# Will this change to a Trainium2 kernel pass its check?

The kernel runs 3 model parts in a row (amd135, samvit, qwen05) on the 8 cores of one Trainium2 chip. It is written with Tile and Bass and kept as a source tree under src/, which a build step joins into one file. The check builds it, runs it in the instruction-level simulator with the race detector on, and compares the outputs with a reference. The source before the change passes.

## The change

~~~diff
--- a/src/amd135/finish.py
+++ b/src/amd135/finish.py
@@ -11,5 +11,4 @@
     exchange.wait_credits(k, s.crd, LAYERS)
     exchange.scatter_rows(k, t.xs[:], t.xb[:], s.xa, s.lxa)
     sends.to_rank0(k, lambda r: k.y0_all[:, r], t.xb[:], s.y0a, s.ly0)
-    k.pool.sem_inc(s.go, 1)
 
--- a/src/amd135/gather.py
+++ b/src/amd135/gather.py
@@ -8,7 +8,6 @@
     exchange.gather(k, t.kg, t.kT[:].rearrange("p c n -> p (c n)"), (s.ka0, s.ka1)[r], s.lk)
     k.pool.wait_ge(s.va, r + 1)
     exchange.gather_rows(k, t.vg, t.vA[:].rearrange("p h e -> p (h e)"), (s.vr0, s.vr1)[r], s.lv)
-    k.pool.sem_inc(s.go, 1)
     in_order(k, r)
 def in_order(k, r):
     t, s = k.t, k.s
--- a/src/amd135/mlp.py
+++ b/src/amd135/mlp.py
@@ -39,7 +39,7 @@
     k.pe.wait_ge(s.hid, 4 * r + j + 1)
     if j >= 2:
         k.pe.wait_ge(s.hT2, 4 * r + j - 1)
-    flips(k.pe, t.bank16(6 + j % 2), t.hid[:, j % 2], 0, 4, t.eye[:, 0]).then_inc(s.th, 1)
+    flips(k.pe, t.bank16(6 + j % 2), t.hid[:, j % 2], 0, 4, t.eye[:, 0], 4).then_inc(s.th, 1)
 def product(k, r, j):
     t, s, pe = k.t, k.s, k.pe
     pe.wait_ge(s.hT2, 4 * r + j + 1)
--- a/src/amd135/plan.py
+++ b/src/amd135/plan.py
@@ -1,5 +1,5 @@
 from src.amd135.config import LOADS
-from src.common.stream import chunks
+from src.common.stream import blocks, chunks, rows
 WK, WV, WQ, WO = 0, 6, 12, 18
 def narrow(r, c):
     return LOADS * r + c // 8, 768 * (c % 8)
@@ -8,15 +8,16 @@
 def down(r, c):
     return LOADS * r + 7 + c // 8, 768 * (c % 8)
 def loads(k, r):
-    w = {n: k.ins["amd135_w_" + n][r] for n in ("q", "k", "v", "o", "gate", "up", "down")}
-    yield (0, chunks(w["k"], 0, 6)), (6 * 768, chunks(w["v"], 0, 2))
-    yield (0, chunks(w["v"], 2, 4)), (4 * 768, chunks(w["q"], 0, 4))
-    yield (0, chunks(w["q"], 4, 2)), (2 * 768, chunks(w["o"], 0, 6))
+    w = {n: rows(k.ins["amd135_w_" + n][r], 6) for n in ("q", "k", "v", "gate", "up")}
+    wo, wd = chunks(k.ins["amd135_w_o"][r]), blocks(k.ins["amd135_w_down"][r], 512)
+    yield (0, w["k"]), (6 * 768, w["v"][:, 0:2])
+    yield (0, w["v"][:, 2:6]), (4 * 768, w["q"][:, 0:4])
+    yield (0, w["q"][:, 4:6]), (2 * 768, wo)
     for name in ("gate", "up"):
         for c in (0, 3):
-            yield (0, chunks(w[name], c, 2)), (2 * 2048, chunks(w[name], c + 2, 1))
-    for c in (0, 8):
-        yield (0, chunks(w["down"], c, 4)), (4 * 768, chunks(w["down"], c + 4, 4))
+            yield (0, w[name][:, c : c + 2]), (2 * 2048, w[name][:, c + 2 : c + 3])
+    for j in (0, 2):
+        yield (0, wd[j]), (4 * 768, wd[j + 1])
 def used(s, r):
     return [(s.qkv, 3 * r + 2), (s.qkv, 3 * r + 3), (s.o, r + 1)] + [(s.gu, 8 * r + 8)] * 4 + [(s.dn, r + 1)] * 2
 
--- a/src/amd135/qkv.py
+++ b/src/amd135/qkv.py
@@ -31,6 +31,7 @@
         v.wait_ge(s.qkv, 3 * r + (1, 3)[which])
         if which == 0:
             v.wait_ge(s.cs, r + 1)
+            v.wait_ge(s.hk, 8 * r)
         src = t.pair(bank)[:, 0:768].rearrange("p (h t e) -> p h t e", t=2, e=32)
         cos = t.csr[:, 2 * which].unsqueeze(1)
         sin = t.csr[:, 2 * which + 1].unsqueeze(1).broadcast_to([P, 12, 32])
--- a/src/common/arena.py
+++ b/src/common/arena.py
@@ -20,7 +20,8 @@
     ("ones32", [P], F32, None),
     ("mnew", [14], BF, None),
     ("tabT", [640], F32, None),
-    ("vrow2", [P], BF, None),
+    ("vrow", [P], BF, None),
+    ("gains", [76], BF, None),
     ("x", [768], F32, None),
     ("xb", [768], BF, None),
     ("hT", [6, P], BF, None),
@@ -43,14 +44,15 @@
     ("hidT", [24, P], BF, None),
     ("stat", [16], F32, None),
     ("lnst", [16], F32, None),
+    ("hank32", [6, 352], BF, "@rb"),
     ("xs", [768], BF, "@qr"),
     ("kp", [2, 768], BF, "@kt"),
     ("vp", [2, 780], BF, "@kt+3072"),
     ("kn", [4, 1024], BF, "@kg"),
     ("kpos", [4, 8, P], BF, "@vg"),
-    ("xq", [768], BF, "@kr"),
-    ("pgh", [8, 14], BF, "@rb"),
-    ("pgx", [8, 14], F32, "@rb+256"),
+    ("xq", [896], BF, "@ra"),
+    ("pgh", [8, 14], BF, "@rb+256"),
+    ("pgx", [8, 14], F32, "@rb+512"),
     ("yq", [8, 112], F32, "@kt"),
     ("qx", [7, 2], F32, "@pT"),
     ("qa", [7, 2], F32, "@pT+64"),
@@ -82,7 +84,6 @@
     ("tabA", [384], F32, "@hidT"),
     ("tabB", [512], F32, "@hidT+1536"),
     ("tq", [1], F32, "@hidT+3584"),
-    ("vrow", [P], BF, "@hidT+3648"),
     ("cs2", [2, 32], BF, "@hidT+3904"),
     ("knock", [16], BF, "@hidT+4096"),
     ("knocks", [8, 16], BF, "@hidT+4160"),
--- a/src/common/consts.py
+++ b/src/common/consts.py
@@ -1,12 +1,16 @@
 import numpy as np
 from concourse import bass
 from src.common.kinds import ALU, BF, CORES, F32, NEG, P
-VECS = [
-    ("samvit_g_a", 24, 6), ("samvit_b_a", 30, 6), ("samvit_g_m", 36, 6), ("samvit_b_m", 42, 6), ("samvit_b_q", 48, 6),
-    ("samvit_b_k", 54, 6), ("qwen05_g_a", 60, 7), ("qwen05_g_m", 67, 7), ("qwen05_b_q", 74, 7), ("qwen05_b_k", 81, 1),
-    ("qwen05_b_v", 82, 1),
+GAINS = [
+    ("samvit_g_a", 24, 6), ("samvit_b_a", 30, 6), ("samvit_g_m", 36, 6), ("samvit_b_m", 42, 6), ("qwen05_g_a", 60, 7),
+    ("qwen05_g_m", 67, 7),
 ]
-COS, NVEC = 83, 85
+CHUNKED = [
+    ("samvit_b_q", 48, 0, 6), ("samvit_b_k", 54, 6, 6), ("qwen05_b_q", 74, 12, 7), ("qwen05_b_k", 81, 19, 1),
+    ("qwen05_b_v", 82, 20, 1),
+]
+TURNS, NROWS = 21, 23
+NVEC = 85
 BROWS = [("samvit_b_v", 0, 1), ("samvit_b_o", 1, 1), ("samvit_b_up", 2, 4), ("samvit_b_down", 6, 1)]
 def token(i, core):
     return 128 * (i // 16) + 16 * core + i % 16
@@ -31,13 +35,13 @@
     nc.sync.dma_start(t.xb[:], x[nc.sync.partition_id()])
     nc.scalar.dma_start(t.tabA[:], a[:, :])
     for i, name in enumerate(("amd135_g_a", "amd135_g_m")):
-        nc.scalar.dma_start(t.vrow[12 * i : 12 * i + 12, :], ins[name][:, :].rearrange("l (n p) -> (l n) p", p=P))
+        out = t.gains[:, 12 * i : 12 * i + 12].rearrange("p (l c) -> p l c", l=2)
+        nc.scalar.dma_start(out, ins[name][:, :].rearrange("l (p c) -> p l c", c=6))
 def build(k):
     nc, t = k.nc, k.t
     v = nc.vector
     v.tensor_copy(t.eye[:], t.tabA[:].rearrange("p (n f) -> p n f", n=3))
-    nc.tensor.transpose(t.bank16(7)[:, 0:24], t.vrow[0:24, :], t.eye[0:24, 0, 0:24])
-    v.tensor_copy(t.vecs[:, 0:24], t.bank16(7)[:, 0:24])
+    v.tensor_copy(t.vecs[:, 0:24], t.gains[:, 0:24])
     v.tensor_copy(t.x[:], t.xb[:])
     nc.gpsimd.memset(t.stat[:, 15:16], -0.5)
     nc.gpsimd.memset(t.vA[:], 1.0)
@@ -48,9 +52,10 @@
     nc.gpsimd.memset(t.brow[:], 0.0)
 def load_turns(k):
     t, s, ins = k.t, k.s, k.ins
-    for eng, j, name in ((k.act, 0, "amd135_cos"), (k.sp, 1, "amd135_sin")):
+    me = k.sp.partition_id()
+    for j, name in enumerate(("amd135_cos", "amd135_sin")):
         turn = ins[name][:, :].rearrange("(j r i) f -> r j i f", r=CORES, i=16)
-        eng.dma_start(t.cs2[:, j], turn[eng.partition_id()]).then_inc(s.lt, 16)
+        k.sp.dma_start(t.cs2[:, j], turn[me]).then_inc(s.lt, 16)
     k.act.dma_start(t.tq[:], k.tab_rows[k.act.partition_id()]).then_inc(s.lm, 16)
     k.act.dma_start(t.tabB[:], k.tab_keys[:, :].broadcast_to([P, 512])).then_inc(s.lm, 16)
 def build_turns(k):
@@ -69,33 +74,50 @@
     k.pe.wait_ge(s.ct, 3)
 def load_later(k):
     t, s, ins, sp = k.t, k.s, k.ins, k.sp
-    for name, col, n in VECS:
-        sp.dma_start(t.vrow2[col - 24 : col - 24 + n, :], ins[name][:].rearrange("(n p) -> n p", p=P)).then_inc(s.lc, 16)
+    for name, col, n in GAINS:
+        sp.dma_start(t.gains[:, col : col + n], ins[name][:].rearrange("(p c) -> p c", c=n)).then_inc(s.lc, 16)
+    for name, _, row, n in CHUNKED:
+        sp.dma_start(t.vrow[row : row + n, :], ins[name][:].rearrange("(n p) -> n p", p=P)).then_inc(s.lc, 16)
     for i, name in enumerate(("qwen05_cos", "qwen05_sin")):
         src = bass.AP(tensor=ins[name][:, :].tensor, offset=0, ap=[[32, 1], [0, 4], [1, 32]])
-        dst = t.vrow2[COS - 24 + i : COS - 23 + i, :].rearrange("p (n e) -> p n e", n=4)
+        dst = t.vrow[TURNS + i : TURNS + i + 1, :].rearrange("p (n e) -> p n e", n=4)
         sp.dma_start(dst, src).then_inc(s.lc, 16)
     sp.dma_start(t.tabT[:], k.tab_turn[:, :]).then_inc(s.lc, 16)
     for name, row, n in BROWS:
         sp.dma_start(t.brow[row : row + n, :], ins[name][:].rearrange("(n f) -> n f", f=768)).then_inc(s.lb, 16)
-    parity = sp.partition_id() % 2
-    bias = ins["samvit_pos_bias"][:, :]
+def load_bias(k):
+    t, s = k.t, k.s
+    parity = k.sp.partition_id() % 2
+    bias = k.ins["samvit_pos_bias"][:, :]
     for a in range(2):
-        src = bass.AP(tensor=bias.tensor, offset=2047 * a + 896 - 128 * parity, ap=[[1, P], [4094, 6], [1, 256]])
-        sp.dma_start(t.hank[:, a], src).then_inc(s.lb, 16)
+        if a:
+            k.sp.wait_ge(s.hk, 4)
+        src = bass.AP(tensor=bias.tensor, offset=2047 * a + 896 - 128 * parity, ap=[[1, 32], [4094, 6], [1, 352]])
+        k.sp.dma_start(t.hank32[0:32], src).then_inc(s.lh, 16)
+def spread_bias(k):
+    t, s = k.t, k.s
+    k.pool.wait_ge(s.kl, 6)
+    for a in range(2):
+        k.pool.wait_ge(s.lh, 16 * a + 16)
+        for i in range(4):
+            out = t.hank[32 * i : 32 * i + 32, a]
+            k.pool.tensor_copy(out, t.hank32[0:32, :, 32 * i : 32 * i + 256]).then_inc(s.hk, 1)
+            k.pool.wait_ge(s.hk, 4 * a + i + 1)
 def build_later(k):
     t, s, v = k.t, k.s, k.dve
-    k.pe.wait_ge(s.lc, 16 * (len(VECS) + 3))
-    columns = t.bank16(7)[:, 0 : NVEC - 24]
+    k.pe.wait_ge(s.lc, 16 * 14)
+    columns = t.bank16(7)[:, 0:NROWS]
     k.pe.wait_ge(s.qt, 2)
-    k.pe.transpose(columns, t.vrow2[0 : NVEC - 24, :], t.eye[0 : NVEC - 24, 0, 0 : NVEC - 24]).then_inc(s.lv2, 1)
+    k.pe.transpose(columns, t.vrow[0:NROWS, :], t.eye[0:NROWS, 0, 0:NROWS]).then_inc(s.lv2, 1)
     v.wait_ge(s.lv2, 1)
-    v.tensor_copy(t.vecs[:, 24:NVEC], columns).then_inc(s.lv2, 1)
+    v.tensor_copy(t.vecs[:, 24:48], t.gains[:, 24:48])
+    v.tensor_copy(t.vecs[:, 60:74], t.gains[:, 60:74])
+    v.tensor_scalar(t.vecs[:, 48:54], columns[:, 0:6], 0.125, None, ALU.mult)
+    v.tensor_copy(t.vecs[:, 54:60], columns[:, 6:12])
+    v.tensor_copy(t.vecs[:, 74:NVEC], columns[:, 12:NROWS]).then_inc(s.lv2, 1)
     v.tensor_copy(t.turn[:], t.tabT[:].rearrange("p (n f) -> p n f", n=5))
     own = t.eye[:, 1, 0:2].unsqueeze(1).broadcast_to([P, 7, 2])
     v.tensor_scalar(t.mnew[:].rearrange("p (g b) -> p g b", b=2), own, -NEG, NEG, ALU.mult, ALU.add)
-    v.wait_ge(s.lv2, 2)
-    v.tensor_scalar(t.vecs[:, 48:54], t.vecs[:, 48:54], 0.125, None, ALU.mult).then_inc(s.lv2, 1)
     k.pe.wait_ge(s.lv2, 2)
 def gain(k, col):
     return lambda c0, c1: k.t.vecs[:, col + c0 : col + c1].unsqueeze(2).broadcast_to([P, c1 - c0, P])
--- a/src/common/norm.py
+++ b/src/common/norm.py
@@ -22,7 +22,7 @@
     t, s = k.t, k.s
     k.pe.wait_ge(s.xb, n + 1)
     for half in range(2):
-        flips(k.pe, t.bank16(6 + half), t.xb, 3 * half, 3, t.eye[:, 0]).then_inc(s.tp, 1)
+        flips(k.pe, t.bank16(6 + half), t.xb, 3 * half, 3, t.eye[:, 0], 6).then_inc(s.tp, 1)
 def layer(k, n, i, need, gain, bias, eps):
     t, s, v = k.t, k.s, k.dve
     v.wait_ge(s.x, need)
--- a/src/common/pe.py
+++ b/src/common/pe.py
@@ -1,12 +1,16 @@
 def wide(pe, dst, lhsT, rhs, start, stop):
     pe.matmul(dst[:, 0:512], lhsT, rhs[:, 0:512], start=start, stop=stop)
     return pe.matmul(dst[:, 512:768], lhsT, rhs[:, 512:768], start=start, stop=stop)
-def flips(pe, bank16, src, first, count, eye):
+def flips(pe, bank16, src, first, count, eye, step=None):
     last = None
     for i in range(count):
-        c = 128 * (first + i)
-        last = pe.transpose(bank16[:, 128 * i : 128 * i + 128], src[:, c : c + 128], eye)
+        c = first + i
+        cols = src[:, 128 * c : 128 * c + 128] if step is None else src[:, c : c + 127 * step + 1 : step]
+        last = pe.transpose(bank16[:, 128 * i : 128 * i + 128], cols, eye)
     return last
+def warm(k, bank, count):
+    for _ in range(count):
+        k.pe.matmul(k.t.bank(bank)[:, 0:384], k.t.eye[:, 0], k.t.eye[:].rearrange("p n f -> p (n f)"), start=True, stop=True)
 def add(pe, out, lhsT, rhs, start=False, stop=False):
     return pe.matmul(out, lhsT, rhs, start=start, stop=stop, skip_group_check=True)
 
--- a/src/common/sends.py
+++ b/src/common/sends.py
@@ -16,5 +16,7 @@
         if rank(arm) == 0:
             for target in range(CORES):
                 rows = src[4 * target : 4 * target + 4]
-                k.pool.remote_dma(dst, rows, remote_sem=arrived, local_sem=left, **route(arm, target, 1))
+                for i, part in enumerate((slice(0, 768), slice(0, 128))):
+                    out = dst[:, 768 * i : 768 * i + part.stop]
+                    k.pool.remote_dma(out, rows[:, part], remote_sem=arrived, local_sem=left, **route(arm, target, 1, i))
 
--- a/src/common/signals.py
+++ b/src/common/signals.py
@@ -6,7 +6,7 @@
 gu sg hid th hT2 dn
 xa lxa y0a ly0 y1a ly1
 pk lpk pv lpv bn
-lc lb lv2 lt lm ct go
+lc lb lh hk lv2 lt lm ct
 kn ck cka ckv hq lhq
 qp qa qd qg pga pgb lpg y2a ly2
 ea ev ep eg es sy
--- a/src/common/stream.py
+++ b/src/common/stream.py
@@ -10,8 +10,12 @@
         rows, width = src.shape[1], src.shape[2]
         dst = k.t.ring[: src.shape[0], n % RING, at : at + rows * width].rearrange("p (r w) -> p r w", r=rows)
         k.sp.dma_start(dst, src).then_inc(k.s.ld[n % RING], 16)
-def chunks(matrix, first, count):
-    return matrix.rearrange("(c p) w -> p c w", p=128)[:, first : first + count]
+def rows(matrix, count):
+    return matrix.rearrange("(p c) w -> p c w", c=count)
+def blocks(matrix, n):
+    return matrix.rearrange("(j p c) w -> j p c w", p=128, c=n // 128)
+def chunks(matrix):
+    return matrix.rearrange("(c p) w -> p c w", p=128)
 def row(k, n, at, width):
     return k.t.ring[:, n % RING, at : at + width]
 
--- a/src/qwen05/begin.py
+++ b/src/qwen05/begin.py
@@ -1,12 +1,11 @@
 from src.qwen05.config import CHUNKS
 def emit(k):
     t, s = k.t, k.s
-    k.pe.wait_ge(s.hq, 1)
-    out = t.bank(0)[:, 0:12].rearrange("p (c b) -> p c b", b=2)
-    for c in range(6):
-        last = k.pe.matmul(out[:, c], t.xq[0:4, 128 * c : 128 * c + 128], t.eye[0:4, 0, 1:4:2], start=True, stop=True)
+    k.pe.wait_ge(s.hq, 2)
+    out = t.bank(0)[:, 0:14].rearrange("p (c b) -> p c b", b=2)
+    for c in range(CHUNKS):
+        last = k.pe.matmul(out[:, c], t.xq[0:4, c : c + 890 : 7], t.eye[0:4, 0, 1:4:2], start=True, stop=True)
     last.then_inc(s.qp, 1)
     k.dve.wait_ge(s.qp, 1)
-    k.dve.tensor_copy(t.qx[:, 6], out[:, 0])
-    k.dve.tensor_copy(t.qx[:, 0:6], out).then_inc(s.qd, 1)
+    k.dve.tensor_copy(t.qx[:], out).then_inc(s.qd, 1)
 
--- a/src/qwen05/finish.py
+++ b/src/qwen05/finish.py
@@ -16,5 +16,6 @@
         last = k.pe.transpose(t.bank16(7)[0:16, 128 * c : 128 * c + 128], t.yb[:, c], t.eye[:, 0])
     last.then_inc(s.qp, 1)
     v.wait_ge(s.qp, 13)
-    v.tensor_copy(t.yo[0:16, :], t.bank16(7)[0:16, 0:896]).then_inc(s.qd, 1)
+    src = t.bank16(7)[0:16, 0:896].rearrange("t (c p) -> t c p", c=CHUNKS)
+    v.tensor_copy(t.yo[0:16, :].rearrange("t (p c) -> t c p", c=CHUNKS), src).then_inc(s.qd, 1)
 
--- a/src/qwen05/mlp.py
+++ b/src/qwen05/mlp.py
@@ -32,7 +32,7 @@
         out = t.bank(6)[:, 16 * m : 16 * m + 16]
         for j, (_, hn) in enumerate(BLOCKS):
             n, first = at("down", j)
-            lhsT = k.t.ring[0:hn, n % 10, first + 128 * m : first + 128 * m + 128]
+            lhsT = k.t.ring[0:hn, n % 10, first + m : first + m + 890 : 7]
             last = pe.matmul(out, lhsT, t.hq[0:hn, 16 * j : 16 * j + 16], start=j == 0, stop=j == 4)
     last.then_inc(s.qp, 1)
     k.dve.wait_ge(s.qp, 12)
--- a/src/qwen05/out.py
+++ b/src/qwen05/out.py
@@ -10,7 +10,7 @@
     for m in range(CHUNKS):
         for c in range(CHUNKS):
             n, first = at("o", c)
-            last = pe.matmul(out[:, m], row(k, n, first + 128 * m, 128), t.qo[:, c], start=c == 0, stop=c == CHUNKS - 1)
+            last = pe.matmul(out[:, m], row(k, n, first + m, 890)[:, ::7], t.qo[:, c], start=c == 0, stop=c == CHUNKS - 1)
     last.then_inc(s.qp, 1)
     k.dve.wait_ge(s.qp, 9)
     k.dve.tensor_tensor(t.px[:], t.qx[:], out, ALU.add).then_inc(s.qd, 1)
--- a/src/qwen05/plan.py
+++ b/src/qwen05/plan.py
@@ -1,4 +1,4 @@
-from src.common.stream import chunks
+from src.common.stream import chunks, rows
 from src.qwen05.config import FIRST_LOAD
 def at(name, c):
     if name == "q":
@@ -10,13 +10,14 @@
 def cache(bk, j):
     return FIRST_LOAD + 6, 1024 * bk + 64 * j
 def loads(k):
-    w = {n: k.ins["qwen05_w_" + n][:, :] for n in ("q", "k", "v", "o", "gate", "up", "down")}
+    w = {n: rows(k.ins["qwen05_w_" + n][:, :], 7) for n in ("q", "k", "v", "gate", "up")}
+    wo, wd = chunks(k.ins["qwen05_w_o"][:, :]), k.ins["qwen05_w_down"]
     past = k.ins["qwen05_v_past"][:, :, :, :].rearrange("b k (p j) e -> p (b k) (j e)", p=128)
-    yield (0, chunks(w["q"], 0, 3)), (3 * 896, chunks(w["q"], 3, 2))
-    yield (0, chunks(w["q"], 5, 2)), (2 * 896, chunks(w["o"], 0, 4))
-    yield (0, chunks(w["o"], 4, 3)), (3 * 896, chunks(w["k"], 0, 7))
-    yield (0, chunks(w["v"], 0, 7)), (7 * 128, chunks(w["gate"], 0, 7))
-    yield (0, chunks(w["up"], 0, 4)), (4 * 608, chunks(w["up"], 4, 3))
-    yield (0, chunks(w["down"][0:512], 0, 4)), (4 * 896, w["down"][512:608].unsqueeze(1))
+    yield (0, w["q"][:, 0:3]), (3 * 896, w["q"][:, 3:5])
+    yield (0, w["q"][:, 5:7]), (2 * 896, wo[:, 0:4])
+    yield (0, wo[:, 4:7]), (3 * 896, w["k"])
+    yield (0, w["v"]), (7 * 128, w["gate"])
+    yield (0, w["up"][:, 0:4]), (4 * 608, w["up"][:, 4:7])
+    yield (0, chunks(wd[0:512, :])), (4 * 896, wd[512:608, :].unsqueeze(1))
     yield (0, past[:, 0:2]), (2 * 1024, past[:, 2:4])
 
--- a/src/samvit/finish.py
+++ b/src/samvit/finish.py
@@ -12,6 +12,6 @@
 def hand_over(k):
     t, s = k.t, k.s
     k.pool.wait_ge(s.x, X0 + 2)
-    sends.deal(k, t.xq[0:4, :], t.xb[:], s.hq, s.lhq)
+    sends.deal(k, t.xq[0:4], t.xb[:], s.hq, s.lhq)
     sends.to_rank0(k, lambda r: k.y1_all[:, r], t.xb[:], s.y1a, s.ly1)
 
--- a/src/samvit/mlp.py
+++ b/src/samvit/mlp.py
@@ -33,7 +33,7 @@
     k.pe.wait_ge(s.hid, HID0 + j + 1)
     if j >= 2:
         k.pe.wait_ge(s.hT2, HID0 + j - 1)
-    flips(k.pe, t.bank16(6 + j % 2), t.hid[:, j % 2], 0, 6, t.eye[:, 0]).then_inc(s.th, 1)
+    flips(k.pe, t.bank16(6 + j % 2), t.hid[:, j % 2], 0, 6, t.eye[:, 0], 6).then_inc(s.th, 1)
 def product(k, j):
     t, s, pe = k.t, k.s, k.pe
     if j == 0:
--- a/src/samvit/plan.py
+++ b/src/samvit/plan.py
@@ -1,4 +1,4 @@
-from src.common.stream import chunks
+from src.common.stream import blocks, chunks, rows
 from src.samvit.config import FIRST_LOAD
 WK, WV, WQ, WO = 0, 6, 12, 18
 def narrow(c):
@@ -8,15 +8,16 @@
 def down(c):
     return FIRST_LOAD + 6 + c // 8, 768 * (c % 8)
 def loads(k):
-    w = {n: k.ins["samvit_w_" + n] for n in ("q", "k", "v", "o", "up", "down")}
-    w = {n: a[:, :] for n, a in w.items()}
-    yield (0, chunks(w["k"], 0, 6)), (6 * 768, chunks(w["v"], 0, 2))
-    yield (0, chunks(w["v"], 2, 4)), (4 * 768, chunks(w["q"], 0, 4))
-    yield (0, chunks(w["q"], 4, 2)), (2 * 768, chunks(w["o"], 0, 6))
+    w = {n: rows(k.ins["samvit_w_" + n][:, :], 6) for n in ("q", "k", "v", "up")}
+    wo, wd = chunks(k.ins["samvit_w_o"][:, :]), blocks(k.ins["samvit_w_down"][:, :], 768)
+    yield (0, w["k"]), (6 * 768, w["v"][:, 0:2])
+    yield (0, w["v"][:, 2:6]), (4 * 768, w["q"][:, 0:4])
+    yield (0, w["q"][:, 4:6]), (2 * 768, wo)
     for c in (0, 2, 4):
-        yield (0, chunks(w["up"], c, 1)), (3072, chunks(w["up"], c + 1, 1))
-    for c in (0, 8, 16):
-        yield (0, chunks(w["down"], c, 4)), (4 * 768, chunks(w["down"], c + 4, 4))
+        yield (0, w["up"][:, c : c + 1]), (3072, w["up"][:, c + 1 : c + 2])
+    yield (0, wd[0]), (6 * 768, wd[1][:, 0:2])
+    yield (0, wd[1][:, 2:6]), (4 * 768, wd[2][:, 0:4])
+    yield (0, wd[2][:, 4:6]), (2 * 768, wd[3])
 def used(s):
     return [(s.qkv, 8), (s.qkv, 9), (s.o, 3)] + [(s.gu, 20)] * 3 + [(s.dn, 3)] * 3
 
--- a/src/samvit/qkv.py
+++ b/src/samvit/qkv.py
@@ -8,7 +8,7 @@
     k.pe.wait_ge(k.s.ld[n % 10], 32 * (n // 10 + 1))
 def products(k):
     t, s, pe = k.t, k.s, k.pe
-    pe.wait_ge(s.lb, 96)
+    pe.wait_ge(s.lb, 64)
     pe.wait_ge(s.ht, 2 * NORM + 2)
     arrive(k, WK)
     turned(k, 0, WK).then_inc(s.qkv, 1)
--- a/src/samvit/swap.py
+++ b/src/samvit/swap.py
@@ -6,5 +6,4 @@
     sends.to_pair(k, t.kp, t.kT[:].rearrange("p c n -> p (c n)"), s.pk, s.lpk)
     k.pool.wait_ge(s.va, ROUND + 1)
     sends.to_pair(k, t.vp, t.vA[:].rearrange("p h e -> p (h e)"), s.pv, s.lpv)
-    k.pool.sem_inc(s.go, 1)
 
--- a/src/schedule.py
+++ b/src/schedule.py
@@ -22,7 +22,7 @@
 from src.samvit import qkv as sam_qkv
 from src.samvit import swap
 AMD135 = """ring kg vg kt eye mask maskw vecs cs csr x xb hT ra rb kr qr kT vA qT mE mL mT pT rs4 mix mixT sg hid hidT stat
-xs brow hank turn mnew tabT vrow2 cs2 tq tabB kn"""
+xs brow hank turn mnew tabT vrow gains hank32 cs2 tq tabB kn"""
 SAMVIT = "ring eye vecs brow hank x xb hT kT vA qT mE mT pT rs4 mix mixT hid hidT stat lnst xs kp vp kn kpos xq"
 QWEN05 = """ring eye vecs turn ones ones32 mnew stat kpos xq pgh pgx yq qx qa qs qm qh qk qc qg qn vt ma mb mc nm d28 qw qwn rq qo
 ph px sq hq yp ys yb yo"""
@@ -38,10 +38,12 @@
     for r in range(LAYERS):
         n, loads = LOADS * r, list(plan.loads(k, r))
         stream.fill_all(k, n, loads[0:3], used[n:])
-        k.sp.wait_ge(s.go, r + 1)
+        k.sp.wait_ge(s.lv, 16 * r + 16)
         stream.fill_all(k, n + 3, loads[3:], used[n + 3 :])
         if r == 0:
             consts.load_later(k)
+            k.sp.wait_ge(s.qt, 1)
+            consts.load_bias(k)
     k.sp.wait_ge(s.pvd, 24)
     cache.load(k)
     n = sam_config.FIRST_LOAD
@@ -50,9 +52,9 @@
     s = k.s
     used, n = plan.used(s, 1)[2:] + sam_plan.used(s), sam_config.FIRST_LOAD + 3
     loads = list(sam_plan.loads(k))[3:]
-    k.sp.wait_ge(s.go, 3)
+    k.sp.wait_ge(s.lxa, 16)
     stream.fill_all(k, n, loads[0:3], used)
-    k.sp.wait_ge(s.go, 4)
+    k.sp.wait_ge(s.lpv, 16)
     stream.fill_all(k, n + 3, loads[3:], used[3:])
     stream.fill_all(k, q_config.FIRST_LOAD, q_plan.loads(k), used[6:])
 def amd135(k):
@@ -70,6 +72,8 @@
             qkv.leave(k, r)
             (consts.build_masks, consts.build_later)[r](k)
             gather.keys_and_values(k, r)
+            if r == 0:
+                consts.spread_bias(k)
             attend.emit(k, r)
             weight = lambda c, r=r: stream.row(k, *plan.narrow(r, plan.WO + c), 768)
             out.product(k, r, 0, weight)
@@ -138,7 +142,7 @@
             k.pool.wait_ge(sem, n)
         for arm in k.pool.switch_core_id(n=128):
             if arm.logical % 8 == 0:
-                k.pool.wait_ge(s.lhq, 8)
+                k.pool.wait_ge(s.lhq, 16)
         k.close((s.qp, 13), (s.qa, 3), (s.qd, 28))
 def run(k):
     nc = k.nc
~~~

## Review

The change moves tiles in the arena, reorders weight rows, and adds the semaphores lh and hk. First question: where does src/schedule.py place the loads and the tile lists of the three phases?

~~~text
$ cat -n src/schedule.py | sed -n '20,99p'
20	from src.samvit import mlp as sam_mlp
21	from src.samvit import plan as sam_plan
22	from src.samvit import qkv as sam_qkv
23	from src.samvit import swap
24	AMD135 = """ring kg vg kt eye mask maskw vecs cs csr x xb hT ra rb kr qr kT vA qT mE mL mT pT rs4 mix mixT sg hid hidT stat
25	xs brow hank turn mnew tabT vrow2 cs2 tq tabB kn"""
26	SAMVIT = "ring eye vecs brow hank x xb hT kT vA qT mE mT pT rs4 mix mixT hid hidT stat lnst xs kp vp kn kpos xq"
27	QWEN05 = """ring eye vecs turn ones ones32 mnew stat kpos xq pgh pgx yq qx qa qs qm qh qk qc qg qn vt ma mb mc nm d28 qw qwn rq qo
28	ph px sq hq yp ys yb yo"""
29	def first_meeting(k):
30	    t, nc = k.t, k.nc
31	    nc.gpsimd.memset(t.knock[:], 0.0)
32	    with k.tc.collective(replica_groups=[list(range(CORES))], shared_outs=[t.knocks[:]], sems=1) as cc:
33	        inc = cc.remote_dma_broadcast_einops(t.knocks[:], t.knock[:], remote_sem=cc.sems[0], repeat="R p f -> S p R f")
34	        cc.wait_inc(cc.sems[0], inc, acquire=[t.knocks[:]], block_collective=True)
35	def feed(k):
36	    s = k.s
37	    used = [None] * RING + plan.used(s, 0) + plan.used(s, 1)
38	    for r in range(LAYERS):
39	        n, loads = LOADS * r, list(plan.loads(k, r))
40	        stream.fill_all(k, n, loads[0:3], used[n:])
41	        k.sp.wait_ge(s.go, r + 1)
42	        stream.fill_all(k, n + 3, loads[3:], used[n + 3 :])
43	        if r == 0:
44	            consts.load_later(k)
45	    k.sp.wait_ge(s.pvd, 24)
46	    cache.load(k)
47	    n = sam_config.FIRST_LOAD
48	    stream.fill_all(k, n, list(sam_plan.loads(k))[0:3], used[n:])
49	def feed_more(k):
50	    s = k.s
51	    used, n = plan.used(s, 1)[2:] + sam_plan.used(s), sam_config.FIRST_LOAD + 3
52	    loads = list(sam_plan.loads(k))[3:]
53	    k.sp.wait_ge(s.go, 3)
54	    stream.fill_all(k, n, loads[0:3], used)
55	    k.sp.wait_ge(s.go, 4)
56	    stream.fill_all(k, n + 3, loads[3:], used[3:])
57	    stream.fill_all(k, q_config.FIRST_LOAD, q_plan.loads(k), used[6:])
58	def amd135(k):
59	    s = k.s
60	    tensors = k.used(AMD135) + [k.y0_all[:, :, :]]
61	    with k.tc.tile_critical(done=k.ended(tensors, (s.ep, s.ea, s.ev, s.eg, s.es))):
62	        consts.load_turns(k)
63	        feed(k)
64	        for r in range(LAYERS):
65	            norm.rms(k, 2 * r, 2 * r, consts.gain(k, 6 * r), EPS)
66	            if r == 0:
67	                consts.build_turns(k)
68	            qkv.products(k, r)
69	            qkv.turns(k, r)
70	            qkv.leave(k, r)
71	            (consts.build_masks, consts.build_later)[r](k)
72	            gather.keys_and_values(k, r)
73	            attend.emit(k, r)
74	            weight = lambda c, r=r: stream.row(k, *plan.narrow(r, plan.WO + c), 768)
75	            out.product(k, r, 0, weight)
76	            out.turn(k, r, 1)
77	            out.turned(k, r, 1)
78	            out.product(k, r, 1, weight)
79	            out.residual(k, r)
80	            gather.release(k, r)
81	            norm.rms(k, 2 * r + 1, 2 * r + 1, consts.gain(k, 12 + 6 * r), EPS)
82	            mlp.emit(k, r)
83	            finish.residual(k, r, r == LAYERS - 1)
84	        finish.hand_over(k, 2 * LAYERS)
85	        for sem in (s.lk, s.lv, s.crl):
86	            k.pool.wait_ge(sem, 16 * LAYERS)
87	        k.pool.wait_ge(s.lxa, 16)
88	        k.pool.wait_ge(s.ly0, 4)
89	        k.close((s.dn, LAYERS), (s.hT2, 8), (s.x, 4))
90	def samvit(k):
91	    s = k.s
92	    tensors = k.used(SAMVIT) + [k.y1_all[:, :, :]]
93	    with k.tc.tile_critical(done=k.ended(tensors, (s.ep, s.ea, s.ev, s.eg, s.es))):
94	        feed_more(k)
95	        sam_finish.begin(k)
96	        norm.layer(k, sam_config.NORM, 0, sam_config.X0, sam_config.G_A, sam_config.B_A, sam_config.EPS)
97	        sam_qkv.products(k)
98	        sam_qkv.leave(k)
99	        swap.keys_and_values(k)
~~~

src/schedule.py line 62 puts load_turns first in amd135, and the tile lists are at lines 24 to 28; vrow was in none of them. Next question: where does src/common/arena.py place ra, rb, kt, pT and the moved tiles, and with which sizes?

~~~text
$ cat -n src/common/arena.py | sed -n '1,80p'
1	from concourse import mybir
2	from src.common.kinds import BF, F32, P
3	BYTES = {BF: 2, F32: 4}
4	RING, SLOT = 10, 6144
5	ROWS = [
6	    ("ring", [RING, SLOT], BF, None),
7	    ("kg", [8, 768], BF, None),
8	    ("vg", [8, 780], BF, None),
9	    ("kt", [6, 1024], BF, None),
10	    ("eye", [3, P], BF, None),
11	    ("mask", [8, 64], BF, None),
12	    ("maskw", [2, P], BF, None),
13	    ("vecs", [96], F32, None),
14	    ("brow", [768], BF, None),
15	    ("cs", [4, 32], F32, None),
16	    ("csr", [4, 32], F32, None),
17	    ("hank", [2, 6, 256], BF, None),
18	    ("turn", [5, P], BF, None),
19	    ("ones", [P], BF, None),
20	    ("ones32", [P], F32, None),
21	    ("mnew", [14], BF, None),
22	    ("tabT", [640], F32, None),
23	    ("vrow2", [P], BF, None),
24	    ("x", [768], F32, None),
25	    ("xb", [768], BF, None),
26	    ("hT", [6, P], BF, None),
27	    ("ra", [768], BF, None),
28	    ("rb", [768], BF, None),
29	    ("kr", [768], BF, None),
30	    ("qr", [768], BF, None),
31	    ("kT", [6, P], BF, None),
32	    ("vA", [12, 65], BF, None),
33	    ("qT", [6, P], BF, None),
34	    ("mE", [2, 6], BF, None),
35	    ("mL", [6], BF, None),
36	    ("mT", [3, P], BF, None),
37	    ("pT", [4, 2, 512], BF, None),
38	    ("rs4", [3, 4], F32, None),
39	    ("mix", [768], BF, None),
40	    ("mixT", [6, P], BF, None),
41	    ("sg", [2, 512], BF, "@pT"),
42	    ("hid", [2, 768], BF, "@pT+4096"),
43	    ("hidT", [24, P], BF, None),
44	    ("stat", [16], F32, None),
45	    ("lnst", [16], F32, None),
46	    ("xs", [768], BF, "@qr"),
47	    ("kp", [2, 768], BF, "@kt"),
48	    ("vp", [2, 780], BF, "@kt+3072"),
49	    ("kn", [4, 1024], BF, "@kg"),
50	    ("kpos", [4, 8, P], BF, "@vg"),
51	    ("xq", [768], BF, "@kr"),
52	    ("pgh", [8, 14], BF, "@rb"),
53	    ("pgx", [8, 14], F32, "@rb+256"),
54	    ("yq", [8, 112], F32, "@kt"),
55	    ("qx", [7, 2], F32, "@pT"),
56	    ("qa", [7, 2], F32, "@pT+64"),
57	    ("qs", [7, 2], F32, "@pT+128"),
58	    ("qm", [8], F32, "@pT+192"),
59	    ("qh", [7, 2], BF, "@pT+256"),
60	    ("qk", [9, 2], BF, "@pT+320"),
61	    ("qc", [30], F32, "@pT+384"),
62	    ("qg", [14, 2], BF, "@pT+512"),
63	    ("qn", [2], BF, "@pT+576"),
64	    ("vt", [P], BF, "@pT+640"),
65	    ("ma", [28], F32, "@pT+896"),
66	    ("mb", [28], F32, "@pT+1024"),
67	    ("mc", [28], BF, "@pT+1152"),
68	    ("nm", [1], F32, "@pT+1216"),
69	    ("d28", [28], BF, "@pT+1280"),
70	    ("qw", [2, 224], BF, "@pT+1344"),
71	    ("qwn", [2, 14], BF, "@pT+2240"),
72	    ("rq", [28], F32, "@pT+2304"),
73	    ("qo", [7, 2], BF, "@pT+2432"),
74	    ("ph", [7, 2], BF, "@pT+2496"),
75	    ("px", [7, 2], F32, "@pT+2560"),
76	    ("sq", [80], BF, "@pT+2624"),
77	    ("hq", [80], BF, "@pT+2816"),
78	    ("yp", [112], F32, "@pT+3008"),
79	    ("ys", [112], F32, "@pT+3456"),
80	    ("yb", [7, 16], BF, "@pT+3904"),
~~~

Placement is known: vrow and the new tile gains replace vrow2; hank32 (6*352*2 = 4224 bytes at rb) covers rb, kr and 1152 bytes of qr; xq (1792 bytes at ra) covers ra and 256 bytes of rb, where pgh would start. The hazards are hank32 against rb, kr, qr and xs, xq against ra and rb, and the order of the vrow and gains writes. Which lines touch these tiles?

~~~text
$ grep -rnE 't\.(ra|rb|kr|qr|xs|xq|pgh|pgx|hank|vrow2?|gains|xa)\b' src
src/qwen05/mlp.py:16:                last = pe.matmul(out, row(k, n, first + h0, hn), t.pgh[:, :, 2 * c : 2 * c + 2], start=c == 0, stop=c == CHUNKS - 1)
src/qwen05/finish.py:11:    x = t.pgx[:].rearrange("p r (c b) -> p c r b", b=2)
src/qwen05/begin.py:7:        last = k.pe.matmul(out[:, c], t.xq[0:4, 128 * c : 128 * c + 128], t.eye[0:4, 0, 1:4:2], start=True, stop=True)
src/qwen05/out.py:20:    exchange.gather(k, t.pgh, t.ph[:].rearrange("p c b -> p (c b)"), s.pga, s.lpg)
src/qwen05/out.py:21:    exchange.gather(k, t.pgx, t.px[:].rearrange("p c b -> p (c b)"), s.pgb, s.lpg)
src/samvit/finish.py:7:    k.dve.tensor_copy(t.x[:], t.xs[:]).then_inc(s.x, 1)
src/samvit/finish.py:15:    sends.deal(k, t.xq[0:4, :], t.xb[:], s.hq, s.lhq)
src/samvit/attend.py:14:        add(k.pe, banks[a], t.eye[:, 2], t.hank[:, a, 2 * g : 2 * g + 2], stop=True).then_inc(s.mx, 1)
src/samvit/attend.py:52:                key_bias = t.hank[:, a, 2 * g + hd, 128 * u : 128 * u + 128]
src/common/norm.py:6:    k.act.activation(t.ra[:], t.x[:], ACT.Square, scale=768.0**-0.5, accum_out=t.stat[:, 0:1]).then_inc(s.ss, 1)
src/common/consts.py:34:        nc.scalar.dma_start(t.vrow[12 * i : 12 * i + 12, :], ins[name][:, :].rearrange("l (n p) -> (l n) p", p=P))
src/common/consts.py:39:    nc.tensor.transpose(t.bank16(7)[:, 0:24], t.vrow[0:24, :], t.eye[0:24, 0, 0:24])
src/common/consts.py:73:        sp.dma_start(t.vrow2[col - 24 : col - 24 + n, :], ins[name][:].rearrange("(n p) -> n p", p=P)).then_inc(s.lc, 16)
src/common/consts.py:76:        dst = t.vrow2[COS - 24 + i : COS - 23 + i, :].rearrange("p (n e) -> p n e", n=4)
src/common/consts.py:85:        sp.dma_start(t.hank[:, a], src).then_inc(s.lb, 16)
src/common/consts.py:91:    k.pe.transpose(columns, t.vrow2[0 : NVEC - 24, :], t.eye[0 : NVEC - 24, 0, 0 : NVEC - 24]).then_inc(s.lv2, 1)
src/amd135/finish.py:12:    exchange.scatter_rows(k, t.xs[:], t.xb[:], s.xa, s.lxa)
src/amd135/qkv.py:24:    src = (t.kr, t.qr)[which]
src/amd135/qkv.py:30:    for which, (bank, out) in enumerate(((0, t.kr), (2, t.qr))):
src/amd135/qkv.py:37:        b = t.rb[:].rearrange("p (h t e) -> p h t e", t=2, e=32)
src/amd135/qkv.py:38:        a = t.ra[:].rearrange("p (h t e) -> p h t e", t=2, e=32)
src/amd135/qkv.py:43:        v.tensor_tensor(out[:], t.ra[:], t.rb[:], ALU.add).then_inc(s.kr, 1)
~~~

For the wait hazards, the question is who waits on or increments go, lb, lc, lt, lv, lxa, lpv, lhq, hq, qt, kl and lv2.

~~~text
$ grep -rnE 's\.(go|lb|lc|lt|lxa|lpv|lhq|hq|qt|kl|lv2|lv|ct|cs)\b' src
src/qwen05/begin.py:4:    k.pe.wait_ge(s.hq, 1)
src/samvit/swap.py:8:    sends.to_pair(k, t.vp, t.vA[:].rearrange("p h e -> p (h e)"), s.pv, s.lpv)
src/samvit/swap.py:9:    k.pool.sem_inc(s.go, 1)
src/samvit/finish.py:15:    sends.deal(k, t.xq[0:4, :], t.xb[:], s.hq, s.lhq)
src/samvit/attend.py:74:    k.pe.wait_ge(s.qt, ROUND + 1)
src/samvit/qkv.py:11:    pe.wait_ge(s.lb, 96)
src/samvit/qkv.py:42:    k.dve.scalar_tensor_tensor(t.qT[:], rows(2), 0.125, over(B_Q8), ALU.mult, ALU.add).then_inc(s.qt, 1)
src/schedule.py:41:        k.sp.wait_ge(s.go, r + 1)
src/schedule.py:53:    k.sp.wait_ge(s.go, 3)
src/schedule.py:55:    k.sp.wait_ge(s.go, 4)
src/schedule.py:85:        for sem in (s.lk, s.lv, s.crl):
src/schedule.py:87:        k.pool.wait_ge(s.lxa, 16)
src/schedule.py:113:        for sem, n in ((s.lpk, 16), (s.lpv, 16), (s.ly1, 4)):
src/schedule.py:141:                k.pool.wait_ge(s.lhq, 8)
src/common/consts.py:53:        eng.dma_start(t.cs2[:, j], turn[eng.partition_id()]).then_inc(s.lt, 16)
src/common/consts.py:58:    v.wait_ge(s.lt, 32)
src/common/consts.py:60:    v.tensor_scalar(t.cs[:, 2:4], t.cs2[:], 0.125, None, ALU.mult).then_inc(s.ct, 1)
src/common/consts.py:61:    v.wait_ge(s.ct, 1)
src/common/consts.py:65:    v.tensor_scalar(t.mask[:], t.tabB[:].rearrange("p (r i) -> p r i", r=8), t.tq[:], NEG, ALU.is_gt, ALU.mult).then_inc(s.ct, 1)
src/common/consts.py:66:    v.wait_ge(s.ct, 2)
src/common/consts.py:68:    v.tensor_copy(t.maskw[:].rearrange("p u (r i) -> p u r i", r=8), rows).then_inc(s.ct, 1)
src/common/consts.py:69:    k.pe.wait_ge(s.ct, 3)
src/common/consts.py:73:        sp.dma_start(t.vrow2[col - 24 : col - 24 + n, :], ins[name][:].rearrange("(n p) -> n p", p=P)).then_inc(s.lc, 16)
src/common/consts.py:77:        sp.dma_start(dst, src).then_inc(s.lc, 16)
src/common/consts.py:78:    sp.dma_start(t.tabT[:], k.tab_turn[:, :]).then_inc(s.lc, 16)
src/common/consts.py:80:        sp.dma_start(t.brow[row : row + n, :], ins[name][:].rearrange("(n f) -> n f", f=768)).then_inc(s.lb, 16)
src/common/consts.py:85:        sp.dma_start(t.hank[:, a], src).then_inc(s.lb, 16)
src/common/consts.py:88:    k.pe.wait_ge(s.lc, 16 * (len(VECS) + 3))
src/common/consts.py:90:    k.pe.wait_ge(s.qt, 2)
src/common/consts.py:91:    k.pe.transpose(columns, t.vrow2[0 : NVEC - 24, :], t.eye[0 : NVEC - 24, 0, 0 : NVEC - 24]).then_inc(s.lv2, 1)
src/common/consts.py:92:    v.wait_ge(s.lv2, 1)
src/common/consts.py:93:    v.tensor_copy(t.vecs[:, 24:NVEC], columns).then_inc(s.lv2, 1)
src/common/consts.py:97:    v.wait_ge(s.lv2, 2)
src/common/consts.py:98:    v.tensor_scalar(t.vecs[:, 48:54], t.vecs[:, 48:54], 0.125, None, ALU.mult).then_inc(s.lv2, 1)
src/common/consts.py:99:    k.pe.wait_ge(s.lv2, 2)
src/amd135/columns.py:10:        pe.wait_ge(s.kl, 6 * r + 2 * g + 2)
src/amd135/finish.py:12:    exchange.scatter_rows(k, t.xs[:], t.xb[:], s.xa, s.lxa)
src/amd135/finish.py:14:    k.pool.sem_inc(s.go, 1)
src/amd135/attend.py:10:    k.pe.wait_ge(s.qt, r + 1)
src/amd135/qkv.py:29:    v.tensor_scalar(t.csr[:], t.cs[:], t.stat[:, 1:2], None, ALU.mult).then_inc(s.cs, 1)
(46 lines in all)
~~~

The greps listed the users: src/amd135/qkv.py lines 24 to 43 write ra, rb, kr and qr, and src/common/norm.py line 6 writes ra. What orders kr and qr against s.qt in src/amd135/qkv.py?

~~~text
$ cat -n src/amd135/qkv.py | sed -n '1,60p'
1	from src.amd135.plan import WK, WQ, WV, narrow
2	from src.common.kinds import ACT, ALU, P
3	from src.common.pe import flips, wide
4	from src.common.stream import row
5	def products(k, r):
6	    t, s, pe = k.t, k.s, k.pe
7	    ready = -1
8	    for i, first in enumerate((WK, WV, WQ)):
9	        for c in range(6):
10	            if i == 0 and c in (0, 3):
11	                pe.wait_ge(s.ht, 4 * r + (1 if c == 0 else 2))
12	            n, at = narrow(r, first + c)
13	            if n > ready:
14	                pe.wait_ge(s.ld[n % 10], 32 * (n // 10 + 1))
15	                ready = n
16	            last = wide(pe, t.pair(i), t.hT[:, c], row(k, n, at, 768), c == 0, c == 5)
17	        last.then_inc(s.qkv, 1)
18	        if i == 1:
19	            keys_side(k, r, 0)
20	    keys_side(k, r, 1)
21	def keys_side(k, r, which):
22	    t, s = k.t, k.s
23	    k.pe.wait_ge(s.kr, 2 * r + which + 1)
24	    src = (t.kr, t.qr)[which]
25	    flips(k.pe, t.bank16(6 + which), src, 0, 6, t.eye[:, 0]).then_inc(s.tk, 1)
26	def turns(k, r):
27	    t, s, v = k.t, k.s, k.dve
28	    v.wait_ge(s.rs, 2 * r + 1)
29	    v.tensor_scalar(t.csr[:], t.cs[:], t.stat[:, 1:2], None, ALU.mult).then_inc(s.cs, 1)
30	    for which, (bank, out) in enumerate(((0, t.kr), (2, t.qr))):
31	        v.wait_ge(s.qkv, 3 * r + (1, 3)[which])
32	        if which == 0:
33	            v.wait_ge(s.cs, r + 1)
34	        src = t.pair(bank)[:, 0:768].rearrange("p (h t e) -> p h t e", t=2, e=32)
35	        cos = t.csr[:, 2 * which].unsqueeze(1)
36	        sin = t.csr[:, 2 * which + 1].unsqueeze(1).broadcast_to([P, 12, 32])
37	        b = t.rb[:].rearrange("p (h t e) -> p h t e", t=2, e=32)
38	        a = t.ra[:].rearrange("p (h t e) -> p h t e", t=2, e=32)
39	        v.tensor_tensor(a, src, cos.unsqueeze(1).broadcast_to([P, 12, 2, 32]), ALU.mult)
40	        v.scalar_tensor_tensor(b[:, :, 0], src[:, :, 1], -1.0, sin, ALU.mult, ALU.mult)
41	        v.tensor_tensor(b[:, :, 1], src[:, :, 0], sin, ALU.mult).then_inc(s.rp, 1)
42	        v.wait_ge(s.rp, 2 * r + which + 1)
43	        v.tensor_tensor(out[:], t.ra[:], t.rb[:], ALU.add).then_inc(s.kr, 1)
44	def leave(k, r):
45	    t, s, a = k.t, k.s, k.act
46	    a.wait_ge(s.qkv, 3 * r + 2)
47	    a.wait_ge(s.rs, 2 * r + 1)
48	    if r:
49	        a.wait_ge(s.lv, 16 * r)
50	    src = t.pair(1)[:, 0:768].rearrange("p (h e) -> p h e", e=64)
51	    a.activation(t.vA[:, :, 0:64], src, ACT.Copy, scale=t.stat[:, 1:2]).then_inc(s.va, 1)
52	    a.wait_ge(s.tk, 2 * r + 1)
53	    if r:
54	        a.wait_ge(s.lk, 16 * r)
55	    a.copy(t.kT[:].rearrange("p c n -> p (c n)"), t.bank16(6)[:, 0:768]).then_inc(s.kt, 1)
56	    a.wait_ge(s.tk, 2 * r + 2)
57	    a.copy(t.qT[:].rearrange("p c n -> p (c n)"), t.bank16(7)[:, 0:768]).then_inc(s.qt, 1)
~~~

For the same hazards and for the permuted transposes: which tiles and semaphores does src/common/norm.py use, and in which order?

~~~text
$ cat -n src/common/norm.py | sed -n '1,60p'
1	from src.common.kinds import ACT, ALU
2	from src.common.pe import flips
3	def rms(k, n, need, gains, eps):
4	    t, s = k.t, k.s
5	    k.act.wait_ge(s.x, need)
6	    k.act.activation(t.ra[:], t.x[:], ACT.Square, scale=768.0**-0.5, accum_out=t.stat[:, 0:1]).then_inc(s.ss, 1)
7	    k.dve.wait_ge(s.x, need)
8	    k.dve.tensor_copy(t.xb[:], t.x[:]).then_inc(s.xb, 1)
9	    turn(k, n)
10	    for half in range(2):
11	        k.dve.wait_ge(s.tp, 2 * n + half + 1)
12	        src = t.bank16(6 + half)[:, 0:384].rearrange("p (c n) -> p c n", c=3)
13	        k.dve.tensor_tensor(t.hT[:, 3 * half : 3 * half + 3], src, gains(3 * half, 3 * half + 3), ALU.mult).then_inc(s.ht, 1)
14	    root(k, n, eps)
15	def root(k, n, eps):
16	    t, s = k.t, k.s
17	    k.pool.wait_ge(s.ss, n + 1)
18	    k.pool.tensor_scalar(t.stat[:, 2:3], t.stat[:, 0:1], eps, None, ALU.add).then_inc(s.st3, 1)
19	    k.pool.wait_ge(s.st3, n + 1)
20	    k.pool.tensor_tensor(t.stat[:, 1:2], t.stat[:, 2:3], t.stat[:, 15:16], ALU.pow).then_inc(s.rs, 1)
21	def turn(k, n):
22	    t, s = k.t, k.s
23	    k.pe.wait_ge(s.xb, n + 1)
24	    for half in range(2):
25	        flips(k.pe, t.bank16(6 + half), t.xb, 3 * half, 3, t.eye[:, 0]).then_inc(s.tp, 1)
26	def layer(k, n, i, need, gain, bias, eps):
27	    t, s, v = k.t, k.s, k.dve
28	    v.wait_ge(s.x, need)
29	    st = t.lnst
30	    for half in range(2):
31	        last = v.bn_stats(st[:, 6 * half : 6 * half + 6], t.x[:, 384 * half : 384 * half + 384])
32	    last.then_inc(s.bn, 1)
33	    v.wait_ge(s.bn, 2 * i + 1)
34	    v.bn_aggr(st[:, 12:14], st[:, 0:12]).then_inc(s.bn, 1)
35	    k.pool.wait_ge(s.bn, 2 * i + 2)
36	    k.pool.tensor_scalar(st[:, 14:15], st[:, 13:14], eps, None, ALU.add).then_inc(s.st3, 1)
37	    k.pool.wait_ge(s.st3, n + 1)
38	    k.pool.tensor_tensor(st[:, 15:16], st[:, 14:15], t.stat[:, 15:16], ALU.pow).then_inc(s.rs, 1)
39	    v.wait_ge(s.rs, n + 1)
40	    v.tensor_scalar(t.xb[:], t.x[:], st[:, 12:13], st[:, 15:16], ALU.subtract, ALU.mult).then_inc(s.xb, 1)
41	    turn(k, n)
42	    for c in range(6):
43	        if c % 3 == 0:
44	            v.wait_ge(s.tp, 2 * n + c // 3 + 1)
45	        src = t.bank16(6 + c // 3)[:, 128 * (c % 3) :][:, 0:128]
46	        g, b = t.vecs[:, gain + c : gain + c + 1], t.vecs[:, bias + c : bias + c + 1]
47	        last = v.tensor_scalar(t.hT[:, c], src, g, b, ALU.mult, ALU.add)
48	        if c % 3 == 2:
49	            last.then_inc(s.ht, 1)
~~~

For the ordering of vrow, gains, tabT and the masks: what stands in src/common/consts.py from the initial loads to build_turns?

~~~text
$ cat -n src/common/consts.py | sed -n '10,88p'
10	BROWS = [("samvit_b_v", 0, 1), ("samvit_b_o", 1, 1), ("samvit_b_up", 2, 4), ("samvit_b_down", 6, 1)]
11	def token(i, core):
12	    return 128 * (i // 16) + 16 * core + i % 16
13	def tables(nc):
14	    p = np.arange(P)
15	    eye = np.eye(P, dtype=np.float32)
16	    stack = (p[:, None] % 64 == p[None, :]).astype(np.float32)
17	    a = nc.inline_tensor(np.concatenate([eye, stack, eye[::-1]], axis=1), name="tab_eye")
18	    keys = np.array([token(i, c) for c in range(CORES) for i in range(64)], np.float32)
19	    b = nc.inline_tensor(keys[None, :], name="tab_keys")
20	    e = p % 64
21	    turned, sign = (e + 32) % 64, np.where(e < 32, -1.0, 1.0)
22	    picks = [(e, 1.0), (64 + e, 1.0), (turned, sign), (64 + turned, sign), (p - e + turned, sign)]
23	    d = nc.inline_tensor(np.concatenate([(p[:, None] == q) * f for q, f in picks], axis=1).astype(np.float32), name="tab_turn")
24	    rows = np.array([[[token(i % 64, c)] for i in range(P)] for c in range(CORES)], np.float32)
25	    c = nc.inline_tensor(rows, name="tab_rows")
26	    return a, b, c, d
27	def load(k):
28	    nc, t, ins = k.nc, k.t, k.ins
29	    a, k.tab_keys, k.tab_rows, k.tab_turn = tables(nc)
30	    x = ins["amd135_x"][:, :].rearrange("(j r i) f -> r j i f", r=CORES, i=16)
31	    nc.sync.dma_start(t.xb[:], x[nc.sync.partition_id()])
32	    nc.scalar.dma_start(t.tabA[:], a[:, :])
33	    for i, name in enumerate(("amd135_g_a", "amd135_g_m")):
34	        nc.scalar.dma_start(t.vrow[12 * i : 12 * i + 12, :], ins[name][:, :].rearrange("l (n p) -> (l n) p", p=P))
35	def build(k):
36	    nc, t = k.nc, k.t
37	    v = nc.vector
38	    v.tensor_copy(t.eye[:], t.tabA[:].rearrange("p (n f) -> p n f", n=3))
39	    nc.tensor.transpose(t.bank16(7)[:, 0:24], t.vrow[0:24, :], t.eye[0:24, 0, 0:24])
40	    v.tensor_copy(t.vecs[:, 0:24], t.bank16(7)[:, 0:24])
41	    v.tensor_copy(t.x[:], t.xb[:])
42	    nc.gpsimd.memset(t.stat[:, 15:16], -0.5)
43	    nc.gpsimd.memset(t.vA[:], 1.0)
44	    nc.gpsimd.memset(t.mT[:], 0.0)
45	    nc.gpsimd.memset(t.pT[:, 1], 0.0)
46	    nc.gpsimd.memset(t.ones[:], 1.0)
47	    nc.gpsimd.memset(t.ones32[:], 1.0)
48	    nc.gpsimd.memset(t.brow[:], 0.0)
49	def load_turns(k):
50	    t, s, ins = k.t, k.s, k.ins
51	    for eng, j, name in ((k.act, 0, "amd135_cos"), (k.sp, 1, "amd135_sin")):
52	        turn = ins[name][:, :].rearrange("(j r i) f -> r j i f", r=CORES, i=16)
53	        eng.dma_start(t.cs2[:, j], turn[eng.partition_id()]).then_inc(s.lt, 16)
54	    k.act.dma_start(t.tq[:], k.tab_rows[k.act.partition_id()]).then_inc(s.lm, 16)
55	    k.act.dma_start(t.tabB[:], k.tab_keys[:, :].broadcast_to([P, 512])).then_inc(s.lm, 16)
56	def build_turns(k):
57	    t, s, v = k.t, k.s, k.dve
58	    v.wait_ge(s.lt, 32)
59	    v.tensor_copy(t.cs[:, 0:2], t.cs2[:])
60	    v.tensor_scalar(t.cs[:, 2:4], t.cs2[:], 0.125, None, ALU.mult).then_inc(s.ct, 1)
61	    v.wait_ge(s.ct, 1)
62	def build_masks(k):
63	    t, s, v = k.t, k.s, k.dve
64	    v.wait_ge(s.lm, 32)
65	    v.tensor_scalar(t.mask[:], t.tabB[:].rearrange("p (r i) -> p r i", r=8), t.tq[:], NEG, ALU.is_gt, ALU.mult).then_inc(s.ct, 1)
66	    v.wait_ge(s.ct, 2)
67	    rows = t.mask[:, :, 0:32].rearrange("p r (u i) -> p u r i", u=2)
68	    v.tensor_copy(t.maskw[:].rearrange("p u (r i) -> p u r i", r=8), rows).then_inc(s.ct, 1)
69	    k.pe.wait_ge(s.ct, 3)
70	def load_later(k):
71	    t, s, ins, sp = k.t, k.s, k.ins, k.sp
72	    for name, col, n in VECS:
73	        sp.dma_start(t.vrow2[col - 24 : col - 24 + n, :], ins[name][:].rearrange("(n p) -> n p", p=P)).then_inc(s.lc, 16)
74	    for i, name in enumerate(("qwen05_cos", "qwen05_sin")):
75	        src = bass.AP(tensor=ins[name][:, :].tensor, offset=0, ap=[[32, 1], [0, 4], [1, 32]])
76	        dst = t.vrow2[COS - 24 + i : COS - 23 + i, :].rearrange("p (n e) -> p n e", n=4)
77	        sp.dma_start(dst, src).then_inc(s.lc, 16)
78	    sp.dma_start(t.tabT[:], k.tab_turn[:, :]).then_inc(s.lc, 16)
79	    for name, row, n in BROWS:
80	        sp.dma_start(t.brow[row : row + n, :], ins[name][:].rearrange("(n f) -> n f", f=768)).then_inc(s.lb, 16)
81	    parity = sp.partition_id() % 2
82	    bias = ins["samvit_pos_bias"][:, :]
83	    for a in range(2):
84	        src = bass.AP(tensor=bias.tensor, offset=2047 * a + 896 - 128 * parity, ap=[[1, P], [4094, 6], [1, 256]])
85	        sp.dma_start(t.hank[:, a], src).then_inc(s.lb, 16)
86	def build_later(k):
87	    t, s, v = k.t, k.s, k.dve
88	    k.pe.wait_ge(s.lc, 16 * (len(VECS) + 3))
~~~

For the new counts: in which files do the exchange and send helpers stand?

~~~text
$ grep -rnE '^ *def |^class ' src/common
src/common/sends.py:4:def to_rank0(k, dst, src, arrived, left):
src/common/sends.py:9:def to_pair(k, dst, src, arrived, left):
src/common/sends.py:14:def deal(k, dst, src, arrived, left):
src/common/norm.py:3:def rms(k, n, need, gains, eps):
src/common/norm.py:15:def root(k, n, eps):
src/common/norm.py:21:def turn(k, n):
src/common/norm.py:26:def layer(k, n, i, need, gain, bias, eps):
src/common/ctx.py:3:class Ctx:
src/common/ctx.py:4:    def __init__(self, tc, ins, outs):
src/common/ctx.py:10:    def used(self, names):
src/common/ctx.py:12:    def ended(self, tensors, engines):
src/common/ctx.py:14:    def close(self, pe, act, dve):
src/common/arena.py:91:class Arena:
src/common/arena.py:92:    def __init__(self, nc):
src/common/arena.py:112:    def bank(self, i):
src/common/arena.py:114:    def bank16(self, i):
src/common/arena.py:116:    def pair(self, i):
src/common/stream.py:2:def fill_all(k, first, loads, used):
src/common/stream.py:5:def fill(k, n, pieces, used):
src/common/stream.py:13:def chunks(matrix, first, count):
src/common/stream.py:15:def row(k, n, at, width):
src/common/routes.py:4:def rank(arm):
src/common/routes.py:6:def route(arm, target, engines, skip=0):
src/common/signals.py:14:class Signals:
src/common/signals.py:15:    def __init__(self, tc, slots):
src/common/consts.py:11:def token(i, core):
src/common/consts.py:13:def tables(nc):
src/common/consts.py:27:def load(k):
src/common/consts.py:35:def build(k):
src/common/consts.py:49:def load_turns(k):
src/common/consts.py:56:def build_turns(k):
src/common/consts.py:62:def build_masks(k):
src/common/consts.py:70:def load_later(k):
src/common/consts.py:86:def build_later(k):
src/common/consts.py:100:def gain(k, col):
src/common/exchange.py:3:def gather(k, dst, src, arrived, left):
src/common/exchange.py:5:def gather_rows(k, dst, src, arrived, left):
src/common/exchange.py:7:def scatter_rows(k, dst, src, arrived, left):
src/common/exchange.py:9:def give_credits(k, credit, left):
src/common/exchange.py:11:def wait_credits(k, credit, rounds):
(53 lines in all)
~~~

The lines showed s.qt rising after both transposes of kr and qr, and src/common/consts.py showed the DMAs and waits; the grep placed exchange and sends. Next question: by which counts do the exchange helpers move data and credits?

~~~text
$ cat -n src/common/exchange.py | sed -n '1,40p'
1	from src.common.kinds import CORES
2	ARRIVED = 16
3	def gather(k, dst, src, arrived, left):
4	    k.pool.remote_dma_broadcast_einops(dst[:], src, remote_sem=arrived, local_sem=left, repeat="R p f -> S p R f")
5	def gather_rows(k, dst, src, arrived, left):
6	    k.pool.remote_dma_broadcast_einops(dst[:], src, remote_sem=arrived, local_sem=left, repeat="R (b i) f -> S (R i) b f", sizes={"i": 16})
7	def scatter_rows(k, dst, src, arrived, left):
8	    k.pool.remote_dma_broadcast_einops(dst, src, remote_sem=arrived, local_sem=left, rearrange="R (S i) f -> S (R i) f", sizes={"i": 16})
9	def give_credits(k, credit, left):
10	    k.pool.remote_sem_update_broadcast(remote_sem=credit, local_sem=left, replica_group_size=CORES)
11	def wait_credits(k, credit, rounds):
12	    k.pool.wait_ge(credit, ARRIVED * rounds)
~~~

For the split deal of xq: what are the present send helpers and their count of transfers?

~~~text
$ cat -n src/common/sends.py | sed -n '1,30p'
1	from src.common.kinds import CORES
2	from src.common.routes import NODE, rank, route
3	ENGINES = 4
4	def to_rank0(k, dst, src, arrived, left):
5	    for arm in k.pool.switch_core_id(n=NODE):
6	        k.pool.remote_dma(dst(rank(arm)), src, remote_sem=arrived, local_sem=left, **route(arm, 0, ENGINES))
7	        if rank(arm):
8	            k.pool.sem_inc(arrived, ENGINES * CORES)
9	def to_pair(k, dst, src, arrived, left):
10	    for arm in k.pool.switch_core_id(n=NODE):
11	        r = rank(arm)
12	        for target, skip in ((r, 0), (r ^ 1, 8)):
13	            k.pool.remote_dma(dst[:, r % 2], src, remote_sem=arrived, local_sem=left, **route(arm, target, 8, skip))
14	def deal(k, dst, src, arrived, left):
15	    for arm in k.pool.switch_core_id(n=NODE):
16	        if rank(arm) == 0:
17	            for target in range(CORES):
18	                rows = src[4 * target : 4 * target + 4]
19	                k.pool.remote_dma(dst, rows, remote_sem=arrived, local_sem=left, **route(arm, target, 1))
~~~

For the wait on s.kl at 6 in spread_bias and for xs credits: what do the gather, in_order and release functions put on the pool queue?

~~~text
$ cat -n src/amd135/gather.py | sed -n '1,50p'
1	from src.amd135.config import PAIRS
2	from src.common import exchange
3	def keys_and_values(k, r):
4	    t, s = k.t, k.s
5	    k.pool.wait_ge(s.kt, r + 1)
6	    if r:
7	        exchange.wait_credits(k, s.crd, r)
8	    exchange.gather(k, t.kg, t.kT[:].rearrange("p c n -> p (c n)"), (s.ka0, s.ka1)[r], s.lk)
9	    k.pool.wait_ge(s.va, r + 1)
10	    exchange.gather_rows(k, t.vg, t.vA[:].rearrange("p h e -> p (h e)"), (s.vr0, s.vr1)[r], s.lv)
11	    k.pool.sem_inc(s.go, 1)
12	    in_order(k, r)
13	def in_order(k, r):
14	    t, s = k.t, k.s
15	    k.pool.wait_ge((s.ka0, s.ka1)[r], exchange.ARRIVED)
16	    src = t.kg[:].rearrange("p r (h b i) -> p h b r i", h=PAIRS, b=8)
17	    for hp in range(PAIRS):
18	        out = t.kt[:, hp].rearrange("p (b r i) -> p b r i", b=8, r=8)
19	        k.pool.tensor_copy(out, src[:, hp]).then_inc(s.kl, 1)
20	def release(k, r):
21	    s = k.s
22	    k.pool.wait_ge(s.pvd, 12 * r + 12)
23	    exchange.give_credits(k, s.crd, s.crl)
~~~

The lines showed that the pool itself raises kl six times before spread_bias, and that lv and crd count 16 a round. For the value hazard of the permuted rows in the MLP: which hid columns meet which down chunk in src/amd135/mlp.py?

~~~text
$ cat -n src/amd135/mlp.py | sed -n '1,65p'
1	from src.amd135.plan import down, hidden
2	from src.common.kinds import ACT, ALU
3	from src.common.pe import flips, wide
4	from src.common.stream import row
5	BLOCKS = 4
6	def emit(k, r):
7	    gate_up(k, r, 0)
8	    gate_up(k, r, 1)
9	    turn(k, r, 0)
10	    for j in range(BLOCKS):
11	        if j + 2 < BLOCKS:
12	            gate_up(k, r, j + 2)
13	        if j + 1 < BLOCKS and j + 2 >= BLOCKS:
14	            turn(k, r, j + 1)
15	        product(k, r, j)
16	        if j + 2 < BLOCKS:
17	            turn(k, r, j + 1)
18	    act(k, r)
19	    dve(k, r)
20	def gate_up(k, r, j):
21	    t, s, pe = k.t, k.s, k.pe
22	    if j >= 2:
23	        pe.wait_ge(s.hid, 4 * r + j - 1)
24	    elif j == 0:
25	        pe.wait_ge(s.ht, 4 * r + 3)
26	    for side, base in enumerate((3, 5)):
27	        for c in range(6):
28	            n, at = hidden(r, base, c)
29	            if j == 0:
30	                if side == 0 and c == 3:
31	                    pe.wait_ge(s.ht, 4 * r + 4)
32	                if c % 3 == 0:
33	                    pe.wait_ge(s.ld[n % 10], 32 * (n // 10 + 1))
34	            out = t.bank(2 * (j % 2) + side)
35	            last = pe.matmul(out, t.hT[:, c], row(k, n, at + 512 * j, 512), start=c == 0, stop=c == 5)
36	        last.then_inc(s.gu, 1)
37	def turn(k, r, j):
38	    t, s = k.t, k.s
39	    k.pe.wait_ge(s.hid, 4 * r + j + 1)
40	    if j >= 2:
41	        k.pe.wait_ge(s.hT2, 4 * r + j - 1)
42	    flips(k.pe, t.bank16(6 + j % 2), t.hid[:, j % 2], 0, 4, t.eye[:, 0]).then_inc(s.th, 1)
43	def product(k, r, j):
44	    t, s, pe = k.t, k.s, k.pe
45	    pe.wait_ge(s.hT2, 4 * r + j + 1)
46	    for c in range(4 * j, 4 * j + 4):
47	        n, at = down(r, c)
48	        if c % 8 == 0:
49	            pe.wait_ge(s.ld[n % 10], 32 * (n // 10 + 1))
50	        last = wide(pe, t.pair(2), t.hidT[:, c], row(k, n, at, 768), c == 0, c == 15)
51	    if j == BLOCKS - 1:
52	        last.then_inc(s.dn, 1)
53	def act(k, r):
54	    t, s, a = k.t, k.s, k.act
55	    a.wait_ge(s.rs, 2 * r + 2)
56	    for j in range(BLOCKS + 1):
57	        if j < BLOCKS:
58	            a.wait_ge(s.gu, 8 * r + 2 * j + 1)
59	            if 4 * r + j >= 2:
60	                a.wait_ge(s.hid, 4 * r + j - 1)
61	            a.activation(t.sg[:, j % 2], t.bank(2 * (j % 2)), ACT.Silu, scale=t.stat[:, 1:2]).then_inc(s.sg, 1)
62	        if j:
63	            a.wait_ge(s.th, 4 * r + j)
64	            dst = t.hidT[:, 4 * j - 4 : 4 * j].rearrange("p c n -> p (c n)")
65	            a.copy(dst, t.bank16(6 + (j - 1) % 2)[:, 0:512]).then_inc(s.hT2, 1)
~~~

src/common/sends.py takes four engines for every core with core 0 as target in to_rank0 and eight for the core itself and its pair in to_pair, so two from core 0 to others stay likely, not proved. The exact SBUF base and pool copy rules also stay open. Question for the check: does the changed kernel pass?

## Verdict

1. The change permutes contracted rows, stages the bias in hank32, moves xq to ra, splits deal and drops s.go.
2. hank32 covers rb, kr and 1152 bytes of qr. The first DMA waits s.qt 1, behind s.kr, both transposes and s.tk (qkv.py 23-57). The second waits s.hk 4. DVE waits s.hk 8 before layer 1 rewrites rb, kr, qr. Remote xs needs credits, given behind spread_bias on the pool.
3. No cycle: the pool raises s.kl itself (gather.py 17-19), SP waits s.lv 16 after K, V and Q loads; s.lxa and s.lpv are local completions behind loads already issued.
4. xq ends at rb+256, where pgh starts; pgh ends at rb+480, pgx starts at rb+512. Square writes ra before s.ss, for which the pool waits ahead of the scatter that feeds core 0.
5. Counts: s.lc 6+5+2+1 = 14 DMAs, s.lb 4*16 = 64, s.hq 2, s.lhq 8*2 = 16.
6. Values: steps 6, 4 and 7 match rows, blocks and gains; wo stays chunked because mix is turned unstrided. hank32 needs 96+256 = 352 columns. Output of the third model is restored by p*7+c.
7. Open: the engine mask from core 0 (two needed), pool copies across partition starts, and the exact SBUF base. Weighing most is step 2, and it comes out ordered.

Forecast: passes.

## The check

~~~text
tile_stack_amd135_samvit_qwen05.py: 42 modules, 1602 lines
Relative error of output 0 in the simulator: 5.981e-03
Relative error of output 1 in the simulator: 7.619e-03
Relative error of output 2 in the simulator: 8.322e-03
1 passed
~~~

## What the pass rests on

The check passed with relative errors of 5.981e-03, 7.619e-03 and 8.322e-03, which answers the question before it. Of the guards read, s.hk 8 on DVE is doubled by s.rs 3, which the pool raises behind spread_bias. The wait of SP on s.qt 1 has no such double in the read lines. What happens without it?

The wait of SP on s.qt at 1 guards the first write of hank32 over rb, kr and qr. Without it the order on SP from s.lv 16 follows the copies of kT and vA on ACT, thus the transposes of kr, but not the second turn on DVE, which writes and reads rb and writes qr, nor the transposes of qr on PE. The bias DMA should then be unordered against those accesses, and the race detector should report it.

~~~diff
--- a/src/schedule.py
+++ b/src/schedule.py
@@ -42,7 +42,6 @@
         stream.fill_all(k, n + 3, loads[3:], used[n + 3 :])
         if r == 0:
             consts.load_later(k)
-            k.sp.wait_ge(s.qt, 1)
             consts.load_bias(k)
     k.sp.wait_ge(s.pvd, 24)
     cache.load(k)
~~~

The run should end in a data race: a RaceCondition between the DMA write of hank32 and accesses of layer 0 to rb or qr, on DVE or PE. The outputs are likely never compared.

~~~text
tile_stack_amd135_samvit_qwen05.py: 42 modules, 1601 lines
E   concourse.bass_interp.WorkerRaceCondition: Worker process crashed during simulation: 1 (exit code 1), 2 (exit code 1), 3 (exit code 1), 4 (exit code 1), 5 (exit code 1), 6 (exit code 1), 7 (exit code 1), 8 (exit code 1)
E   Worker 1 raised bass_rust.RaceCondition: Single-core race (core 0)
E   WRITE(timed_kernel/hank32_135) without proper synchronization with prior op READ(timed_kernel/rb_117) which is DVE instruction #17, but this WRITE is only synchronized with DVE instructions through #13. The current op is SDMA packets on HWDGE queue of SP (qSPDynamicHW) engines 0,1,2,3,4,5,6,7,8,9,10,11,12,13,14,15 (#39 on engine 0).
E   Prior Instruction I-384 : DVE TensorTensor wait:S[rp]>=2 out=[dt.bfloat16@timed_kernel/qr_119_set:[[768, 128], [1, 768]]] in=[dt.bfloat16@timed_kernel/ra_116_set:[[768, 128], [1, 768]], dt.bfloat16@timed_kernel/rb_117_set:[[768, 128], [1, 768]]] op=AluOpType.add  update:S[kr]++1 layer=timed_kernel
E   Current Instruction I-249 :  SP DMACopy out=[dt.bfloat16@timed_kernel/hank32_135_set:[[2112, 32], [352, 6], [1, 352]], R64[SP_bcreg0_lo:SP_bcreg0_hi]] in=[dt.bfloat16@samvit_pos_bias_set:R[SP_tmp_5969][[1, 32], [4094, 6], [1, 352]], R64[SP_bcreg0_lo:SP_bcreg0_hi]] queue=qSPDynamicHW mode=Copy oob_is_err=True cce_op=AluOpType.bypass single_packet=False ant_dge_precooked=True  update:S[lh]+=16 layer=timed_kernel
E   Prior READ AP: PhysicalAccessPattern(ap=[[768, 128], [1, 768]], offset=0, dtype=dt.bfloat16, dynamic_ap_info=None, memref='timed_kernel/rb_117', memsetref='timed_kernel/rb_117_set', shape_register=None, bass_ap=None)
E   Current WRITE AP: PhysicalAccessPattern(ap=[[2112, 32], [352, 6], [1, 352]], offset=0, dtype=dt.bfloat16, dynamic_ap_info=None, memref='timed_kernel/hank32_135', memsetref='timed_kernel/hank32_135_set', shape_register=None, bass_ap=None)
E   Shadow view of prior READ:108
E   Shadow view of current WRITE:191
E   Prior Instruction Traceback:
E     File "test_sim_stack_amd135_samvit_qwen05.py", line 1161, in test_tile_stack_amd135_samvit_qwen05
E       _rtest()
E     File "test_sim_stack_amd135_samvit_qwen05.py", line 867, in test_tile_stack_amd135_samvit_qwen05
E       _ret = tile_stack_amd135_samvit_qwen05_kernel(tc, ins, outs)
E     File "src/main.py:13, in tile_stack_amd135_samvit_qwen05_kernel
E       schedule__run(common_ctx__Ctx(tc, ins, outs))
E     File "src/schedule.py:153, in schedule__run
E       schedule__amd135(k)
E     File "src/schedule.py:70, in schedule__amd135
E       amd135_qkv__turns(k, r)
E     File "src/amd135/qkv.py:44, in amd135_qkv__turns
E       v.tensor_tensor(out[:], t.ra[:], t.rb[:], common_kinds__ALU.add).then_inc(s.kr, 1)
E   Current Instruction Traceback:
E     File "test_sim_stack_amd135_samvit_qwen05.py", line 1161, in test_tile_stack_amd135_samvit_qwen05
E       _rtest()
E     File "test_sim_stack_amd135_samvit_qwen05.py", line 867, in test_tile_stack_amd135_samvit_qwen05
E       _ret = tile_stack_amd135_samvit_qwen05_kernel(tc, ins, outs)
E     File "src/main.py:13, in tile_stack_amd135_samvit_qwen05_kernel
E       schedule__run(common_ctx__Ctx(tc, ins, outs))
E     File "src/schedule.py:153, in schedule__run
E       schedule__amd135(k)
E     File "src/schedule.py:64, in schedule__amd135
E       schedule__feed(k)
E     File "src/schedule.py:45, in schedule__feed
E       common_consts__load_bias(k)
E     File "src/common/consts.py:96, in common_consts__load_bias
E       k.sp.dma_start(t.hank32[0:32], src).then_inc(s.lh, 16)
E   caused by RuntimeError: in instruction I-249: OpDebugInfo(OpDebugInfoData { op_name: None, tensorizer_id: None, filename: Some("tile_stack_amd135_samvit_qwen05.py"), lineno: Some(774), bass_funcname: Some("common_consts__load_bias"), kernel_name: Some("test_tile_stack_amd135_samvit_qwen05:timed_kernel"), 
E   (The other workers' errors are in this exception's `raised`, and on stderr.)
1 failed
~~~

## Why

In src/common/arena.py the changed kernel lays hank32 over rb, kr and the front of qr. In src/schedule.py SP waits for s.qt at 1 before load_bias starts the first DMA into hank32. ACT raises s.qt after s.tk, PE raises s.tk after s.kr, and DVE raises s.kr with its add of ra and rb. The changed kernel passed; without that wait the run ended in a RaceCondition between this DMA and the DVE read of rb. The runs isolate this wait alone, not s.hk, xq or the permuted rows.

In these runs the hank32 DMA over rb held when SP waited on a semaphore raised after the last layer-0 use of rb, and failed when that wait was gone; before the change, hank had bytes of its own.

Read before the verdict: src/schedule.py:20-99, src/common/arena.py:1-80, src/amd135/qkv.py:1-60, src/common/norm.py:1-60, src/common/consts.py:10-88, src/common/exchange.py:1-40, src/common/sends.py:1-30, src/amd135/gather.py:1-50, src/amd135/mlp.py:1-65.
